# Will this change to a Trainium2 kernel pass its check?

The kernel runs 3 model parts in a row (mamba780, stable3, mt5d) on the 8 cores of one Trainium2 chip. It is written with Tile and Bass and kept as a source tree under src/, which a build step joins into one file. The check builds it, runs it in the instruction-level simulator with the race detector on, and compares the outputs with a reference. The source before the change passes.

## The change

~~~diff
--- a/src/schedule.py
+++ b/src/schedule.py
@@ -21,10 +21,12 @@
     m = mamba_plan.Weights(core)
     m_out = mamba_out.Output(core, m)
     s = stable_plan.Weights(core)
-    for i in range(3):
-        s.load(i)
     kt = stable_keys.Transposer(core)
-    for i in range(6):
+    s.load(0)
+    kt.load(0)
+    s.load(1)
+    s.load(2)
+    for i in range(1, 6):
         kt.load(i)
     s.load_small(core)
     t_gains = mt5_plan.Gains(core)
@@ -35,18 +37,18 @@
     m_out.send(*mamba.front(core, m, early))
     folded.begin()
     folded.tile(0)
+    kt.pump(CHUNK, banks=(1, 2, 3, 7))
     y0 = m_out.finish()
     folded.tile(1)
     folded.tile(2)
     folded.rows()
-    kt.pump(CHUNK)
     folded.scale_singles()
-    kt.pump(2, "a")
+    t_gains = t_gains.columns(core)
+    tab = tables.Tables(core, s)
+    kt.pump(3, "a")
     cached = stable_plan.Values(core)
     xn = norm.normalized(core, s, y0)
-    kt.pump(3, "a")
-    t_gains = t_gains.columns(core)
-    tab = tables.Tables(core, s)
+    kt.pump(2, "a")
     h = norm.transposed(core, s, xn)
     new_token = qkv.Turned(core, s, qkv.project(h, folded))
     turned = new_token.queries()
~~~

## Review

The change moves key loads, pumps, gains columns and tables in schedule.py. What does the schedule in src/schedule.py look like around the moved calls?

~~~text
$ cat -n src/schedule.py | sed -n '1,80p'
1	from src.common.consts import Consts
2	from src.common.warm import Warmer
3	from src.handover import Handover
4	from src.mamba780 import layer as mamba
5	from src.mamba780 import outproj as mamba_out
6	from src.mamba780 import plan as mamba_plan
7	from src.mt5d import layer as mt5
8	from src.mt5d import memory as mt5_memory
9	from src.mt5d import norm as mt5_norm
10	from src.mt5d import plan as mt5_plan
11	from src.mt5d import selfattn as mt5_self
12	from src.mt5d.blocks import PAIRS, SLOTS, Heads
13	from src.stable3 import fold, norm, oproj, qkv, scores, softmax, tables, values
14	from src.stable3 import keys as stable_keys
15	from src.stable3 import plan as stable_plan
16	CHUNK = 5
17	def run(core):
18	    nc, stream = core.nc, core.stream
19	    nc.scalar.preload_act_table_set(Consts.LN_EXP)
20	    core.consts = Consts(core)
21	    m = mamba_plan.Weights(core)
22	    m_out = mamba_out.Output(core, m)
23	    s = stable_plan.Weights(core)
24	    for i in range(3):
25	        s.load(i)
26	    kt = stable_keys.Transposer(core)
27	    for i in range(6):
28	        kt.load(i)
29	    s.load_small(core)
30	    t_gains = mt5_plan.Gains(core)
31	    folded = fold.Fold(core, s)
32	    def early():
33	        s.small_vectors(core)
34	        folded.diagonals(m.acts)
35	    m_out.send(*mamba.front(core, m, early))
36	    folded.begin()
37	    folded.tile(0)
38	    y0 = m_out.finish()
39	    folded.tile(1)
40	    folded.tile(2)
41	    folded.rows()
42	    kt.pump(CHUNK)
43	    folded.scale_singles()
44	    kt.pump(2, "a")
45	    cached = stable_plan.Values(core)
46	    xn = norm.normalized(core, s, y0)
47	    kt.pump(3, "a")
48	    t_gains = t_gains.columns(core)
49	    tab = tables.Tables(core, s)
50	    h = norm.transposed(core, s, xn)
51	    new_token = qkv.Turned(core, s, qkv.project(h, folded))
52	    turned = new_token.queries()
53	    kt.pump(2, "av")
54	    new_token.keys_and_values()
55	    spread = scores.spread_queries(core, s, tab, turned, kt)
56	    out = stable_plan.Output(core)
57	    own = new_token.own_scores()
58	    sc, sm = scores.CacheScores(core, s, kt, spread), softmax.Softmax(core, s)
59	    mix = values.Mix(core, s, tab, sm.p)
60	    sc.chunk(CHUNK)
61	    sc.chunk(CHUNK)
62	    sm.row_parts(0, sc.out)
63	    sc.chunk(CHUNK)
64	    cached.load_last()
65	    out.load("near")
66	    sm.row_maximum(0, own, 2)
67	    sc.chunk()
68	    sm.exponents(0, sc.out, 3)
69	    sm.row_parts(1, sc.out)
70	    sc.chunk()
71	    sm.row_maximum(1, own, 2)
72	    sc.chunk()
73	    sm.exponents(1, sc.out, 3)
74	    sm.row_parts(2, sc.out)
75	    mix.group_total(0)
76	    mix.chunk(0, cached)
77	    sm.row_maximum(2, own, 2)
78	    mix.chunk(1, cached)
79	    handover = Handover(core, s)
80	    sm.exponents(2, sc.out, 3)
~~~

The schedule showed three kt.pump calls of 5, 2 and 3, then 2, with columns and tables between, and CHUNK at 5. How does src/stable3/keys.py place its tiles, and what does pump do with its banks and engine arguments?

~~~text
$ cat -n src/stable3/keys.py | sed -n '1,80p'
1	from src.common.transpose import transpose
2	from src.common.types import BF, P
3	from src.stable3 import config as c
4	from src.stable3 import plan
5	PER_BANK = 8
6	CHUNK_BLOCKS = plan.CHUNK // 2 * c.BLOCKS
7	UNITS = c.PAIRS * c.BLOCKS // PER_BANK
8	PER_CHUNK = CHUNK_BLOCKS // PER_BANK
9	class Transposer:
10	    BEFORE, BESIDE = (0, 1, 6, 7), (0, 1, 4, 7)
11	    def __init__(self, core):
12	        self.core, self.keys = core, plan.Keys(core)
13	        self.done, self.chunks = 0, []
14	        self.load = self.keys.load
15	    def block(self, pair, k):
16	        i = pair * c.BLOCKS + k
17	        assert i < self.done * PER_BANK, "this block has not been transposed"
18	        return self.chunks[i // CHUNK_BLOCKS][:, i % CHUNK_BLOCKS, :]
19	    def pump(self, units, engines="vavav", banks=BEFORE):
20	        for n in range(min(units, UNITS - self.done)):
21	            self._step(self.done, engines[n % len(engines)], banks[self.done % len(banks)])
22	            self.done += 1
23	    def _bank(self, b):
24	        return self.core.arena.bank(b, [P, PER_BANK, P], BF, name=f"s_kt{self.done}bank{b}")
25	    def _step(self, unit, engine, bank):
26	        ps = self._bank(bank)
27	        self._fill(unit)(ps)
28	        self._empty(unit)(self.core.nc.scalar if engine == "a" else self.core.nc.vector, ps)
29	    def _fill(self, unit):
30	        chunk, at = divmod(unit * PER_BANK, CHUNK_BLOCKS)
31	        if at == 0:
32	            self.chunks.append(self.keys.transposed_chunk(chunk))
33	        flat = self.keys.raw[chunk][:].rearrange("p b f -> p (b f)")
34	        def fill(ps):
35	            for j in range(PER_BANK):
36	                last = transpose(self.core, ps[:, j, :], flat[:, (at + j) * P : (at + j + 1) * P])
37	            return last
38	        return fill
39	    def _empty(self, unit):
40	        chunk, at = divmod(unit * PER_BANK, CHUNK_BLOCKS)
41	        dst = self.chunks[chunk][:, at : at + PER_BANK, :]
42	        scalar = self.core.nc.scalar
43	        return lambda engine, ps: (engine.copy if engine is scalar else engine.tensor_copy)(dst, ps[:])
~~~

keys.py showed pump picking PSUM banks by unit number modulo the tuple, with fills by transpose and a drain on scalar or vector; placements come from plan.Keys. Where does src/stable3/plan.py place raw key chunks, transposed chunks and weights?

~~~text
$ cat -n src/stable3/plan.py | sed -n '1,80p'
1	from src.common import stream, vectors
2	from src.common.types import BF, F32, P
3	from src.common.vectors import rows_of
4	from src.stable3 import config as c
5	CHUNK = 16
6	class Weights:
7	    def __init__(self, core):
8	        self.core, self.width = core, 3 * c.COLS
9	        region = core.arena.region("wqkv")
10	        self.small = core.arena.region("l2")
11	        self.late = core.arena.region("l2b")
12	        self.tiles, self.at = [], {}
13	        for i, (first, count) in enumerate(c.TILES):
14	            blocks = list(range(first, first + count))
15	            blocks += [k + c.KX for k in blocks if k + c.KX < c.KD]
16	            self.at.update({k: (i, n) for n, k in enumerate(blocks)})
17	            size = len(blocks) * self.width
18	            t = region.tile([P, size + 8], BF, name=f"s_wqkv{i}")
19	            core.nc.vector.memset(t[:, size:], 0.0)
20	            self.tiles.append(t)
21	    def load(self, i):
22	        t, (first, count) = self.tiles[i], c.TILES[i]
23	        parts = []
24	        for j, n in enumerate("qkv"):
25	            src = self.core.ins["stable3_w_" + n]
26	            for at, start in ((0, first),) + (((count, first + c.KX),) if first + c.KX < c.KD else ()):
27	                rows = stream.rows_by_block(src[start * P : (start + count) * P, :], P)
28	                dst = t[:, at * self.width : (at + count) * self.width].rearrange("p (k c) -> p k c", k=count)
29	                parts.append((dst[:, :, j * c.COLS : (j + 1) * c.COLS], rows))
30	        self.core.stream.load(t, *parts)
31	    def blocks_of(self, tile):
32	        return [k for k, (i, _) in self.at.items() if i == tile]
33	    def columns(self, k, first, last):
34	        tile, n = self.at[k]
35	        return self.tiles[tile][:, n * self.width + first : n * self.width + last]
36	    def load_small(self, core):
37	        ins, small = core.ins, core.consts.keep
38	        self.rows = small.tile([2 * c.KD, P], BF, name="s_rows")
39	        for i, n in enumerate(("g_a", "b_a")):
40	            stream.small(core, self.rows[i * c.KD : (i + 1) * c.KD, :], rows_of(ins["stable3_" + n]), "gpsimd")
41	        self.angle_row = small.tile([1, 2 * c.HALF], BF, name="s_anglerow")
42	        for i, n in enumerate(("cos", "sin")):
43	            stream.small(core, self.angle_row[:, i * c.HALF : (i + 1) * c.HALF], ins["stable3_" + n][:, :], "gpsimd")
44	    def small_vectors(self, core):
45	        nc, t = core.nc, core.consts.keep.tile
46	        ps = vectors.columns(core, self.rows, 1, "s_rowps")
47	        self.gains, self.gains32 = t([P, 2, c.KD], BF, name="s_gains"), t([P, 2, c.KD], F32, name="s_gains32")
48	        for tile in (self.gains, self.gains32):
49	            nc.vector.tensor_copy(tile[:].rearrange("p i k -> p (i k)"), ps[:])
50	        ps = vectors.on_all_partitions(core, self.angle_row, c.B, 1, "s_angleps")
51	        self.angles = t([c.B, 2, c.HALF], F32, name="s_angles")
52	        nc.vector.tensor_copy(self.angles[:].rearrange("b i e -> b (i e)"), ps[:])
53	def cache_view(cache, first, count):
54	    return cache[first : first + count].rearrange("b h (p s) e -> (h p) b (s e)", s=c.SLO)
55	SLOT = CHUNK * c.SLO * c.E * 2
56	class Keys:
57	    def __init__(self, core):
58	        self.core, self.at = core, core.arena.region("kt").at
59	        self.raw = []
60	        for i in range(c.B // CHUNK):
61	            t = core.arena.place(self.at + (i + 1) * SLOT, [P, CHUNK, c.SLO * c.E], BF, f"s_kin{i}")
62	            self.raw.append(t)
63	    def load(self, i):
64	        t = self.raw[i]
65	        self.core.stream.load(t, (t[:], cache_view(self.core.ins["stable3_k_past"], i * CHUNK, CHUNK)))
66	    def transposed_chunk(self, i):
67	        return self.core.arena.place(self.at + i * SLOT, [P, CHUNK // 2 * c.BLOCKS, P], BF, f"s_kt{i}")
68	class Values:
69	    def __init__(self, core):
70	        self.core, self.chunks = core, []
71	        region = core.arena.region("vc")
72	        for _ in range(c.B // CHUNK - 1):
73	            self._load(region)
74	    def load_last(self):
75	        self._load(self.core.arena.region("vlast"))
76	    def _load(self, region):
77	        i = len(self.chunks)
78	        t = region.tile([P, CHUNK, c.SLO * c.E], BF, name=f"s_v{i}")
79	        self.core.stream.load(t, (t[:], cache_view(self.core.ins["stable3_v_past"], i * CHUNK, CHUNK)))
80	        self.chunks.append(t)
~~~

keys.py showed pump asking core.arena for a bank per unit. Which lines over the whole of src/ ask for a PSUM bank or define the arena's bank, so that the owners of banks 1, 2, 3 and 7 can be listed?

~~~text
$ grep -rnE 'bank\(|banks|BESIDE|BEFORE' src
src/main.py:32:    with tc.sbuf_pool(name="arena", bufs=1) as sbuf, tc.psum_pool(name="banks", bufs=1) as psum:
src/stable3/norm.py:28:        ps = core.arena.bank(bank, [P, blocks, P], BF, name=f"s_xt{bank}")
src/stable3/values.py:13:        self.total = core.arena.bank(5, [P, c.HEADS, c.B], name="s_lps")
src/stable3/values.py:31:        self.sums = core.arena.bank(0, [P, c.PAIRS, 2, c.HEADS], name="s_ops")
src/stable3/values.py:38:        ps = core.arena.bank((4, 7, 2)[i % 3], [P, PAIRS_A_CHUNK, parts, c.HEADS], name=f"s_pvps{i}")
src/stable3/tables.py:23:        ps = core.arena.bank(1, [P, c.BLOCKS, c.E], BF, name="s_tableps")
src/stable3/fold.py:20:        self.ps, self.columns = bank(4, [P, 2, 512], name="s_qkvps"), bank(0, [P, BLOCKS], name="s_biasps")
src/stable3/fold.py:41:        ps = self.core.arena.bank(PAIRS[self.turn % 2], [P, 2, 512], name=f"s_foldps{k}")
src/stable3/scores.py:10:        kt.pump(1, banks=kt.BEFORE)
src/stable3/scores.py:11:        ps = core.arena.bank(3 - k % 2, [P, c.PAIRS, 2, c.HEADS], name=f"s_qsps{k}")
src/stable3/scores.py:30:            self.ps = self.core.arena.bank(5 + bank, [P, PAIRS_A_BANK, c.COMBOS, c.HEADS], name=f"s_sps{bank}")
src/stable3/scores.py:34:                self.kt.pump(1, "av"[self.kt.done % 2], self.kt.BESIDE)
src/stable3/softmax.py:21:        ps = self.core.arena.bank(bank, [c.B, c.HEADS, c.SHI], name=f"s_maxps{g}")
src/stable3/softmax.py:29:        ps = core.arena.bank(bank, [P, GROUP], BF, name=f"s_maxrow{g}")
src/stable3/qkv.py:33:        ps = core.arena.bank(2, [c.E, c.HEADS, c.B], BF, name="s_qtps")
src/stable3/oproj.py:11:    ps = core.arena.bank(5, [P, c.NEAR], name="s_nearps")
src/stable3/oproj.py:24:            self.ps = self.core.arena.bank(0, [P, c.FAR], name="s_farps")
src/stable3/keys.py:10:    BEFORE, BESIDE = (0, 1, 6, 7), (0, 1, 4, 7)
src/stable3/keys.py:19:    def pump(self, units, engines="vavav", banks=BEFORE):
src/stable3/keys.py:21:            self._step(self.done, engines[n % len(engines)], banks[self.done % len(banks)])
src/stable3/keys.py:23:    def _bank(self, b):
src/stable3/keys.py:24:        return self.core.arena.bank(b, [P, PER_BANK, P], BF, name=f"s_kt{self.done}bank{b}")
src/stable3/keys.py:26:        ps = self._bank(bank)
src/mamba780/mix.py:7:    ps = core.arena.bank(6, [P, c.T], name="m_linkps")
src/mamba780/mix.py:14:    ps = core.arena.bank(2, [P, c.VB, P], BF, name="m_valps")
src/mamba780/mix.py:31:    ps = core.arena.bank(3, [P, c.VB, c.T], name="m_mixps")
src/mamba780/mix.py:50:    total = core.arena.bank(2, [P, 1], name="m_sqps")
src/mamba780/inproj.py:10:        ps = a.bank(bank, [P, count, c.T], BF, name=f"m_xt{bank}")
src/mamba780/inproj.py:23:    ps = a.bank(6, [P, c.T], F32, name="m_rps")
src/mamba780/inproj.py:31:        self.ps = core.arena.bank(bank, [P, blocks, c.T], F32, name=name)
src/mamba780/decay.py:8:    ps = core.arena.bank(6, [P, c.HEADS], F32, name="m_dtps")
src/mamba780/decay.py:23:    ps = a.bank(6, [P, c.HEADS], F32, name="m_runps")
src/mamba780/decay.py:29:        ps = a.bank(bank, [P, len(heads), c.T], F32, name=f"m_runb{bank}")
src/mamba780/vectors.py:23:        ps = core.arena.bank(7, [P, c.HEADS, c.KD], BF, name="m_wdtps")
src/mamba780/conv.py:20:    ps = core.arena.bank(bank, [P, len(blocks), c.T], name=f"m_conv{bank}")
src/mamba780/outproj.py:20:            ps = core.arena.bank(4 + b, [P, PER_BANK], name=f"m_yps{b}")
src/mamba780/outproj.py:35:        ps = core.arena.bank(1, [P, c.COLS], name="m_ysum")
src/common/warm.py:6:        self.out = core.arena.bank(bank, [P, COLS], F32, name="warm_" + name)
src/common/arena.py:46:    def bank(self, first, shape, dtype=F32, name=None):
src/common/vectors.py:7:    ps = core.arena.bank(bank, [P, n + n % 2], BF, name=name)
(62 lines in all)
~~~

plan.py lines 55 to 67 put raw chunk i at slot i+1 and transposed chunk i at slot i; the bank grep listed 40 of 62 lines, naming fold, outproj, tables and mamba users. How does src/common/arena.py build regions, place and bank, and what does it check about overlap and order?

~~~text
$ cat -n src/common/arena.py | sed -n '1,80p'
1	from src.common.types import BF, BYTES, F32
2	BANK = 2048
3	SBUF_PLAN = {
4	    "kt": (0, 71_680),
5	    "vc": (71_680, 51_200),
6	    "vlast": (61_440, 10_240),
7	    "l1": (71_680, 51_200),
8	    "wqkv": (122_880, 38_496),
9	    "so": (122_880, 20_480),
10	    "l2b": (143_360, 17_920),
11	    "mw": (161_376, 33_952),
12	    "l2": (161_376, 33_952),
13	    "keep": (195_328, 17_248),
14	    "tw": (0, 61_440),
15	    "tm": (71_680, 51_200),
16	    "l3": (161_376, 33_952),
17	}
18	def size_of(shape, dtype):
19	    need = BYTES[dtype]
20	    for n in shape[1:]:
21	        need *= n
22	    return -(-need // 32) * 32
23	class Region:
24	    def __init__(self, arena, name):
25	        self.arena, self.name = arena, name
26	        self.at, self.size = SBUF_PLAN[name]
27	        self.end = self.at + self.size
28	    def tile(self, shape, dtype=BF, name=None):
29	        need = size_of(shape, dtype)
30	        assert self.at + need <= self.end, f"region {self.name} is full at {name}: {need} > {self.end - self.at}"
31	        offset, self.at = self.at, self.at + need
32	        return self.arena.place(offset, shape, dtype, name)
33	class Arena:
34	    def __init__(self, sbuf, psum):
35	        self.sbuf, self.psum = sbuf, psum
36	        self.places = {}
37	    def region(self, name):
38	        return Region(self, name)
39	    def place(self, offset, shape, dtype, name):
40	        self.places[name] = (offset, size_of(shape, dtype))
41	        return self.sbuf.tile(list(shape), dtype, offset=offset, name=name)
42	    def over(self, old, shape, dtype=BF, name=None):
43	        at, size = self.places[old]
44	        assert size_of(shape, dtype) <= size, f"{name} does not fit over {old}"
45	        return self.place(at, shape, dtype, name)
46	    def bank(self, first, shape, dtype=F32, name=None):
47	        return self.psum.tile(list(shape), dtype, offset=first * BANK, name=name)
~~~

The bank list named src/stable3/fold.py lines 20 and 41 as bank users with columns, PAIRS and turn. Which banks do its tiles hold across begin, tile, rows and scale_singles?

~~~text
$ cat -n src/stable3/fold.py | sed -n '1,80p'
1	from src.common.matmul import BankGroup
2	from src.common.types import ALU, BF, P
3	from src.stable3 import config as c
4	HALF = 3 * c.COLS // 2
5	BLOCK = 120
6	BLOCKS = 2 * HALF // BLOCK
7	PAIRS = (2, 6)
8	class Fold:
9	    def __init__(self, core, w):
10	        self.core, self.w, self.turn = core, w, 0
11	    def diagonals(self, spare):
12	        self.diag = spare.tile([P, c.KD, P], BF, name="s_gaindiag")
13	        gains = self.w.gains[:, 0, :].unsqueeze(2).to_broadcast([P, c.KD, P])
14	        self.core.nc.gpsimd.affine_select(
15	            out=self.diag[:], in_=gains, pattern=[[0, c.KD], [-1, P]], compare_op=ALU.is_equal, fill=0.0, base=0, channel_multiplier=1
16	        )
17	        self.parts = spare.tile([P, 2, BLOCKS], BF, name="s_biasparts")
18	    def begin(self):
19	        nc, bank = self.core.nc, self.core.arena.bank
20	        self.ps, self.columns = bank(4, [P, 2, 512], name="s_qkvps"), bank(0, [P, BLOCKS], name="s_biasps")
21	        self.halves = [BankGroup(nc, BLOCKS + c.KX) for _ in range(2)]
22	        self.bias = BankGroup(nc, c.KD * BLOCKS)
23	    def add(self, half, lhsT, k):
24	        self.halves[half](self.ps[:, half, :HALF], lhsT, self.w.columns(k, half * HALF, (half + 1) * HALF))
25	    def tile(self, i):
26	        for k in self.w.blocks_of(i):
27	            if k >= c.KX:
28	                continue
29	            twins = [k, k + c.KX] if k + c.KX < c.KD else [k]
30	            for j in twins:
31	                for m in range(BLOCKS):
32	                    self.bias(self.columns[:, m : m + 1], self.w.columns(j, m * BLOCK, m * BLOCK + P), self.w.gains[:, 1, j : j + 1])
33	            if len(twins) == 2:
34	                self._scale(k, twins)
35	    def scale_singles(self):
36	        for k in range(c.KD - c.KX, c.KX):
37	            own = self.w.columns(k, 0, 2 * HALF)
38	            self.core.nc.vector.tensor_scalar(own, own, self.w.gains32[:, 0, k : k + 1], None, op0=ALU.mult)
39	    def _scale(self, k, twins):
40	        nc, own = self.core.nc, self.w.columns(k, 0, 2 * HALF)
41	        ps = self.core.arena.bank(PAIRS[self.turn % 2], [P, 2, 512], name=f"s_foldps{k}")
42	        for half in range(2):
43	            for n, j in enumerate(twins):
44	                cols = self.w.columns(j, half * HALF, (half + 1) * HALF)
45	                nc.tensor.matmul(ps[:, half, :HALF], lhsT=self.diag[:, j, :], rhs=cols, start=n == 0, stop=n == 1)
46	        (nc.vector.tensor_copy if self.turn % 2 else nc.scalar.copy)(own.rearrange("p (i f) -> p i f", i=2), ps[:, :, :HALF])
47	        self.turn += 1
48	    def rows(self):
49	        nc, parts, ident = self.core.nc, self.parts, self.core.consts.ident
50	        nc.vector.tensor_copy(parts[:, 0, :], self.columns[:])
51	        nc.vector.scalar_tensor_tensor(parts[:, 1, :], parts[:, 0, :], -1.0, self.columns[:], op0=ALU.mult, op1=ALU.add)
52	        for m in range(BLOCKS):
53	            half, first = divmod(m * BLOCK, HALF)
54	            for i in range(2):
55	                column = parts[:BLOCK, i, m : m + 1].to_broadcast([BLOCK, P])
56	                self.halves[half](self.ps[:, half, first : first + BLOCK], column, ident[:BLOCK, :BLOCK])
~~~

The bank list showed src/stable3/tables.py line 23 taking bank 1. Where does Tables place its SBUF tiles, and which engines and inputs does it use, now that it runs before the pump of 3?

~~~text
$ cat -n src/stable3/tables.py | sed -n '1,60p'
1	from src.common.transpose import transpose
2	from src.common.types import ALU, BF, F32, P
3	from src.stable3 import config as c
4	class Tables:
5	    def __init__(self, core, w):
6	        nc, ident, small = core.nc, core.consts.ident, w.small
7	        grid = small.tile([P, c.BLOCKS, c.COMBOS], F32, name="s_grid")
8	        nc.gpsimd.memset(grid[:], 1.0)
9	        steps = [[P, c.BLOCKS], [-c.E, c.COMBOS]]
10	        nc.gpsimd.affine_select(out=grid[:], in_=grid[:], pattern=steps, compare_op=ALU.is_ge, fill=0.0, base=0, channel_multiplier=1)
11	        steps = [[-P, c.BLOCKS], [c.E, c.COMBOS]]
12	        nc.gpsimd.affine_select(
13	            out=grid[:], in_=grid[:], pattern=steps, compare_op=ALU.is_ge, fill=0.0, base=c.E - 1, channel_multiplier=-1
14	        )
15	        self.holds = small.tile([P, len(c.PARTS)], F32, name="s_holds")
16	        for k in range(c.BLOCKS):
17	            combos = c.combos(k)
18	            nc.gpsimd.tensor_copy(self.holds[:, c.FIRST_PART[k] : c.FIRST_PART[k + 1]], grid[:, k, combos[0] : combos[-1] + 1])
19	        self.spread = small.tile([c.E, c.COMBOS, c.E], BF, name="s_spread")
20	        nc.gpsimd.tensor_copy(self.spread[:], ident[: c.E, : c.E].unsqueeze(1).to_broadcast([c.E, c.COMBOS, c.E]))
21	        self.fold = small.tile([P, c.BLOCKS, P], BF, name="s_fold")
22	        nc.gpsimd.memset(self.fold[:], 0.0)
23	        ps = core.arena.bank(1, [P, c.BLOCKS, c.E], BF, name="s_tableps")
24	        for k in range(c.BLOCKS):
25	            transpose(core, ps[:, k, :], self.spread_block(k))
26	        nc.scalar.copy(self.fold[:, :, : c.E], ps[:])
27	    def spread_block(self, k):
28	        return self.spread[:].rearrange("e c f -> e (c f)")[:, k * P : (k + 1) * P]
~~~

Tables takes its tiles from w.small. schedule.py line 48 rebinds t_gains by mt5_plan.Gains.columns, which the change moves ahead of Values. What region, bank and engine does columns use in src/mt5d/plan.py, and does it read anything that Values later covers?

~~~text
$ cat -n src/mt5d/plan.py | sed -n '1,60p'
1	from src.common import stream, vectors
2	from src.common.types import BF, CORES, P
3	from src.mt5d import config as c
4	class Gains:
5	    def __init__(self, core):
6	        self.rows = core.consts.keep.tile([3 * c.KD, P], BF, name="t_rows")
7	        for i, n in enumerate(("g_a", "g_c", "g_m")):
8	            stream.small(core, self.rows[i * c.KD : (i + 1) * c.KD, :], vectors.rows_of(core.ins["mt5d_" + n]), "gpsimd")
9	    def columns(self, core):
10	        ps = vectors.columns(core, self.rows, 1, "t_rowps")
11	        out = core.consts.keep.tile([P, 3, c.KD], BF, name="t_gains")
12	        core.nc.vector.tensor_copy(out[:].rearrange("p i j -> p (i j)"), ps[:])
13	        return out
14	class Weights:
15	    def __init__(self, core, gains, mem_side):
16	        self.core = core
17	        self.region, self.mem_side = core.arena.region("tw"), mem_side
18	        self.acts = core.arena.region("l3")
19	        self.w = {}
20	        self.gains = gains
21	    def load_qkv(self):
22	        w = self.w["qkv"] = self.region.tile([P, 3, c.KD, c.COLS], BF, name="t_wqkv")
23	        parts = [(w[:, i, :, :], stream.rows_by_block(self._dram(n), P)) for i, n in enumerate("qkv")]
24	        self.core.stream.load(w, *parts)
25	    def load_memory(self):
26	        load = self.core.stream.load
27	        self.mem = self.region.tile([P, c.MB, c.D], BF, name="t_mem")
28	        load(self.mem, (self.mem[:], self.core.ins["mt5d_mem"].rearrange("(p m) d -> p m d", m=c.MB)))
29	    def load_memory_weights(self):
30	        load = self.core.stream.load
31	        for n in ("ck", "cv"):
32	            w = self.w[n] = self.region.tile([P, c.KD, c.SLOT], BF, name="t_w" + n)
33	            load(w, (w[:], stream.rows_by_block(self._dram(n), P)))
34	    def load_square(self, n):
35	        if n == "co":
36	            w = self.w[n] = self.region.tile([c.SLOT, CORES * c.D], BF, name="t_wco")
37	            src = stream.rows_by_block(self._dram(n), c.SLOT)
38	            self.core.stream.load(w, (w[:].rearrange("p (j c) -> p j c", j=CORES), src))
39	            return
40	        size = c.KD * c.D
41	        w = self.region.tile([P, size + c.PAD], BF, name="t_w" + n)
42	        if n == "cq":
43	            self.core.nc.gpsimd.memset(w[:, size:], 0.0)
44	        self.w[n] = w
45	        dst = w[:, :size].rearrange("p (j c) -> p j c", j=c.KD)
46	        self.core.stream.load(w, (dst, stream.rows_by_block(self._dram(n), P)))
47	    def load_gate_up(self):
48	        load = self.core.stream.load
49	        for n in ("gate", "up"):
50	            w = self.w[n] = self.region.tile([P, c.KD, c.HID], BF, name="t_w" + n)
51	            load(w, (w[:], stream.rows_by_block(self._dram(n), P)))
52	    def load_down(self):
53	        load = self.core.stream.load
54	        w = self.w["down"] = self.region.tile([P, CORES * c.HB, c.COLS], BF, name="t_wdown")
55	        load(w, (w[:], stream.rows_by_block(self._dram("down"), P)))
56	    def _dram(self, n):
57	        return self.core.ins["mt5d_w_" + n][:, :]
~~~

For mt5d, columns uses keep and bank 1. Banks are tiles of a psum_pool and SBUF places are tiles of a sbuf_pool with an explicit offset, by arena.py lines 41 and 47. Which docs pages state how explicit offsets and engine order work?

~~~text
$ grep -rnE 'tile_critical|done=|offset=|overlapping|program order|same memory|wait_inc|keepalive' docs
(library or docs, not printed)
~~~

The docs grep pointed to trainium-docs/programming-models/02-tile.md, lines 48 to 65 on offsets. What do lines 44 to 75 say on when overlapping tiles wait and when the build refuses?

~~~text
$ cat -n docs/trainium-docs/programming-models/02-tile.md | sed -n '44,92p'
(library or docs, not printed)
~~~

The bank list named src/main.py line 32, where the sbuf and psum pools are opened. Which scheduling settings does src/main.py give the context, in particular whether engines keep the traced order?

~~~text
$ cat -n src/main.py | sed -n '1,60p'
1	from src import schedule
2	from src.common.arena import Arena
3	from src.common.core import Core
4	from src.common.stream import Stream
5	ALL = ("core_a", "core_b", "hbm")
6	def input_shard_spec():
7	    cols = (None, ALL)
8	    return {
9	        "mamba780_w_z": cols,
10	        "mamba780_w_dt": cols,
11	        "mamba780_dt_bias": (ALL,),
12	        "mamba780_a_log": (ALL,),
13	        "mamba780_skip": (ALL,),
14	        "mamba780_g_o": (ALL,),
15	        "mamba780_w_o": (ALL, None),
16	        "stable3_w_q": cols,
17	        "stable3_w_k": cols,
18	        "stable3_w_v": cols,
19	        "stable3_k_past": (None, ALL, None, None),
20	        "stable3_v_past": (None, ALL, None, None),
21	        "mt5d_w_q": cols,
22	        "mt5d_w_ck": cols,
23	        "mt5d_w_cv": cols,
24	        "mt5d_w_k": cols,
25	        "mt5d_w_v": cols,
26	        "mt5d_w_gate": cols,
27	        "mt5d_w_up": cols,
28	        "mt5d_w_down": cols,
29	    }
30	def tile_stack_mamba780_stable3_mt5d_kernel(tc, ins, outs):
31	    nc = tc.nc
32	    with tc.sbuf_pool(name="arena", bufs=1) as sbuf, tc.psum_pool(name="banks", bufs=1) as psum:
33	        core = Core(tc, ins, outs, Arena(sbuf, psum))
34	        core.stream = Stream(core)
35	        with tc.manual_schedule():
36	            schedule.run(core)
~~~

The docs give overlapping tiles waits by last use, and main.py line 35 keeps the traced order. Tables lies in l2, which arena.py puts under l3, and plan.py line 18 of mt5d makes acts from l3. When does schedule.py first open l3 and hand it on?

~~~text
$ cat -n src/schedule.py | sed -n '79,145p'
79	    handover = Handover(core, s)
80	    sm.exponents(2, sc.out, 3)
81	    new = sm.new_weights(own)
82	    mix.chunk(2, cached)
83	    mix.group_total(1)
84	    mix.chunk(3, cached)
85	    t = mt5_plan.Weights(core, t_gains, handover.mem_side)
86	    t.load_memory()
87	    t.load_qkv()
88	    t.load_memory_weights()
89	    t.load_square("o")
90	    mix.group_total(2)
91	    mix.begin(new, new_token.v)
92	    mix.fold(range(0, 3))
93	    mix.chunk(4, cached)
94	    mix.chunk(5, cached)
95	    mix.fold(range(3, 5))
96	    mix.fold(range(5, 6))
97	    mixes = handover.mixes(mix.finish())
98	    memt = mt5_memory.transposed(core, t)
99	    keys, vals = mt5_memory.project(core, t, memt)
100	    mask = mt5_self.causal(core, t)
101	    h_self, h_cross = Heads(core, t, PAIRS, "t_qself"), Heads(core, t, SLOTS, "t_qcross")
102	    Warmer(core, 7, "mixes").run(8)
103	    x2 = handover.near(out, y0)
104	    handover.source_keys(keys)
105	    far = oproj.Far(core, s, mixes, out, y0, x2)
106	    stream.hold(x2)
107	    t.load_square("cq")
108	    Warmer(core, 7, "x2").run(6)
109	    h, x0 = mt5_norm.first(core, t, x2)
110	    rows = handover.qkv(mt5_self.project(core, t, h))
111	    handover.source_values(vals)
112	    stream.hold(handover.t_qkv)
113	    t.load_square("co")
114	    t.load_gate_up()
115	    t.load_down()
116	    out.load("far")
117	    Warmer(core, 7, "qkv").run(6)
118	    xs = mt5_self.run(core, t, rows, x0, mask, h_self)
119	    xc = mt5.cross_half(core, t, xs, handover.keys, handover.values, h_cross)
120	    mt5.mlp_half(core, t, xc, far)
~~~

schedule.py opens l3 at Weights in line 85 and first hands it to mt5_memory in line 98, after mix.finish at line 97.

## Verdict

1. The change interleaves key and weight loads, pumps chunk 0 before finish on banks 1, 2, 3, 7, and moves columns and Tables before normalized.
2. PSUM: s_biasps holds bank 0 and s_qkvps banks 4 and 5 (fold.py 20); the new units take 1, 2, 3, 7, 1. Fold pairs 2-3 and 6-7 end inside _scale, m_ysum takes bank 1 (outproj.py 35), and 02-tile.md 48 orders overlapping tiles. Units 5 to 9 keep banks 1, 6, 7, 0, 1.
3. SBUF: s_kt0 lies in slot 0, ahead of raw 0 in slot 1 (plan.py 61, 67). s_kt1 covers raw 0, written from unit 5, after units 0 to 4 read it.
4. Order: main.py 35 keeps traced order. The pump waits for key load 0, traced right after s.load(0); m_out.send precedes it, so finish is delayed, not blocked.
5. Tables lies in l2, where mw tiles are ordered by overlap. The reads of Tables in mix.fold end at schedule.py 96; the mt5d calls that are handed l3 come after 97.
6. Weightiest risk: Tables' bytes under l3. Its last use comes before, so no cycle is likely. Likely passes.

Forecast: passes.

## The check

~~~text
tile_stack_mamba780_stable3_mt5d.py: 45 modules, 1716 lines
Relative error of output 0 in the simulator: 4.538e-03
Relative error of output 1 in the simulator: 5.551e-03
Relative error of output 2 in the simulator: 8.415e-03
1 passed
~~~

## What the pass rests on

The changed kernel passed, with relative errors of 4.538e-03, 5.551e-03 and 8.415e-03 in its three outputs. The bank choice at schedule.py's early pump is now under test: does the kernel still build if the five early units take the default banks 0, 1, 6, 7, with s_biasps in bank 0 from begin to rows?

The tuple (1, 2, 3, 7) keeps the early key units off bank 0, where fold.py line 20 places s_biasps, written by tile(0) to tile(2) and last read by rows. With BEFORE, unit 0 takes bank 0. Its first transpose must wait for the vector reads in rows, which need the bias matmuls of tile(1) and tile(2); these stand behind that transpose on the tensor engine in the traced order of main.py line 35. The waits should close a cycle, which the scheduler should report at the build.

~~~diff
--- a/src/schedule.py
+++ b/src/schedule.py
@@ -37,7 +37,7 @@
     m_out.send(*mamba.front(core, m, early))
     folded.begin()
     folded.tile(0)
-    kt.pump(CHUNK, banks=(1, 2, 3, 7))
+    kt.pump(CHUNK)
     y0 = m_out.finish()
     folded.tile(1)
     folded.tile(2)
~~~

A deadlock at the build is likely: Tile's scheduler should report instructions or a tile slot waiting for ever, likely naming s_kt0bank0 and s_biasps, before any of the 8 cores runs.

~~~text
tile_stack_mamba780_stable3_mt5d.py: 45 modules, 1716 lines
E   concourse.bass_interp.DeadlockException: Deadlock detected!
E   Tile s_v0_1035 (needed by I-2937, InstRemoteWaitInc from src/common/stream.py:37) is waiting for a slot of tag 'offset=71680 bytes=10240 bufs=1 align_bytes=32' of pool 'arena' (bufs=1); live tiles on the bytes of that tag's free slots: m_every_199, m_x_128.
E   Tile s_kt0bank0_766 (needed by I-768, InstMatmult from src/common/transpose.py:4) is waiting for a slot of tag 'offset=0 bytes=2048 bufs=1 align_bytes=32' of pool 'banks' (bufs=1); all of that tag's slots are held by s_biasps_677.
E   If the tiles on a line above must be live at the same time, raise bufs= for their tag or give some of them another tag.
E   If tiles on the same bytes must be live at the same time, give one of them other bytes, for example with offset= or a larger ring window.
Core 0 deadlocked waiting for tile slot s_v0_1035 (space=SB, bytes=1310720, tag=Some("offset=71680 bytes=10240 bufs=1 align_bytes=32_arena_95")) in I-2937
Core 0 deadlocked waiting for tile slot s_kt0bank0_766 (space=PSUM, bytes=262144, tag=Some("offset=0 bytes=2048 bufs=1 align_bytes=32_banks_98")) in I-768
(cores stuck: [0]; every core's waits and its program are in check.log)
1 failed
~~~

## Why

In src/schedule.py the change pumps the first five key units after folded.tile(0) and before folded.rows(). There s_biasps still holds bank 0: fold.py places it in begin, tile(1) and tile(2) have yet to write it, and rows reads it. The tuple (1, 2, 3, 7) gives those units banks 1, 2, 3, 7 and 1, and that version passed. With the tuple removed, unit 0 took bank 0 and Tile's scheduler stopped the build: s_kt0bank0 was waiting for a slot held by s_biasps. This bears out the bank choice; no run isolates the load order or the earlier columns and Tables calls. In these runs a key unit on bank 0 between tile(0) and rows deadlocked the build; the versions that passed gave key units bank 0 after rows.

Read before the verdict: src/schedule.py:1-80, src/stable3/keys.py:1-80, src/stable3/plan.py:1-80, src/common/arena.py:1-80, src/stable3/fold.py:1-80, src/stable3/tables.py:1-60, src/mt5d/plan.py:1-60, docs/trainium-docs/programming-models/02-tile.md:44-92, src/main.py:1-60, src/schedule.py:79-145.
